# Will this change to a Trainium2 kernel pass its check?

The kernel runs 3 model parts in a row (gpt2xl, stablelm, starcoder3) on the 8 cores of one Trainium2 chip. It is written with Tile and Bass and kept as a source tree under src/, which a build step joins into one file. The check builds it, runs it in the instruction-level simulator with the race detector on, and compares the outputs with a reference. The source before the change passes.

## The change

~~~diff
--- a/src/chain.py
+++ b/src/chain.py
@@ -51,8 +51,7 @@
     yield Mark("up0")
     yield from s("down0", p.mlp[0].down(middle.finish.sum.turn_done))
     yield Mark("down0")
-    yield from pause(0.7 * SUM)
-    yield Until("half1")
+    yield from pause(SUM)
     yield Urgent(2)
     yield from s("norm2", middle.finish.add())
     p.finish2.residual(middle.finish.y)
--- a/src/filler.py
+++ b/src/filler.py
@@ -34,13 +34,10 @@
     projection = p.projection[1]
     yield Until("up0")
     k.stream.issue(*p.w2.rest_loads())
+    yield Until("down0")
     yield from s("mix1", attend.Mix(k, SECOND, heads, projection.place).run(lead=3))
-    yield Mark("mix1")
     yield Urgent(False)
-    yield Until("down0")
-    yield from s("proj1", projection.project(p.wo, range(2)))
-    yield Mark("half1")
-    yield from s("proj1", projection.project(p.wo, range(2, SECOND.turns)))
+    yield from s("proj1", projection.project(p.wo))
     yield Mark("parts1")
     yield Urgent(True)
     yield from pause(1.05 * SUM)
--- a/src/gpt2xl/mix.py
+++ b/src/gpt2xl/mix.py
@@ -18,10 +18,10 @@
         turns = self.chunk.turns
         out = self.mix[i][:].rearrange("p t (s q) -> p t s q", s=CORES)
         return out[:, :, :, first // turns : (first + count) // turns], source.rearrange(f"p s ({self.chunk.order}) -> p t s q", t=turns)
-    def project(self, w, turns=None):
+    def project(self, w):
         k, nc = self.k, self.k.nc
         pair, third = self.mix
-        for t in turns or range(self.chunk.turns):
+        for t in range(self.chunk.turns):
             for i in range(D // COL // 2):
                 banks = [k.arena.acc()[:, 0:COL] for _ in range(2)]
                 blocks = [slice((2 * i + x) * COL, (2 * i + x + 1) * COL) for x in range(2)]
~~~

## Review

The diff reorders the filler thread: the mix1 step now starts after Until("down0"), and the marks mix1 and half1 vanish, as does the chain's Until("half1"). The question of this read of src/filler.py is which steps stand around mix1 and proj1 and which other marks the filler waits for or sets.

~~~text
$ cat -n src/filler.py | sed -n '1,75p'
1	from src.common.exchange import EXCHANGE, SUM
2	from src.common.weave import Mark, Until, Urgent, pause
3	from src.gpt2xl import attend, qkv
4	from src.gpt2xl.config import CHUNKS, OWN_HEADS
5	from src.stablelm import load as load2
6	from src.starcoder3 import load as load3
7	from src.starcoder3.cache import Cache
8	from src import tail
9	_, SECOND = CHUNKS
10	def values(p):
11	    yield Until("queries")
12	    yield Urgent(-1)
13	    yield from p.scoped("qkv1", qkv.project_v(p.k, SECOND, p.att.v, p.norm1.columns, p.heads, p.k.nc.scalar.copy))
14	    yield Mark("values")
15	def run(p):
16	    k, s, small, heads, att = p.k, p.scoped, p.small, p.heads, p.att
17	    h = p.norm1.columns
18	    yield from pause(1.7 * EXCHANGE)
19	    yield Until("projected")
20	    order, maxima = s("order", p.norm1.order()), attend.Maxima(k, heads)
21	    for part in range(3):
22	        next(order)
23	        yield from s("qkv1", qkv.project_qk(k, SECOND, att.qk, h, heads, (part,)))
24	    yield from order
25	    yield Mark("queries")
26	    yield Urgent(True)
27	    yield from s("max1", maxima.scores(SECOND.tiles, range(OWN_HEADS)))
28	    yield 0, 1200
29	    yield from s("max1", maxima.turn())
30	    yield Until("values")
31	    yield Until("middle")
32	    p.w2 = load2.Weights(k)
33	    k.stream.issue(*p.w.down_loads(), *p.w2.main_loads(), after=p.norm2[0].wait)
34	    projection = p.projection[1]
35	    yield Until("up0")
36	    k.stream.issue(*p.w2.rest_loads())
37	    yield from s("mix1", attend.Mix(k, SECOND, heads, projection.place).run(lead=3))
38	    yield Mark("mix1")
39	    yield Urgent(False)
40	    yield Until("down0")
41	    yield from s("proj1", projection.project(p.wo, range(2)))
42	    yield Mark("half1")
43	    yield from s("proj1", projection.project(p.wo, range(2, SECOND.turns)))
44	    yield Mark("parts1")
45	    yield Urgent(True)
46	    yield from pause(1.05 * SUM)
47	    yield Until("own1")
48	    yield from s("proj1", projection.add(p.wo, p.own[1]))
49	    yield Until("norm2")
50	    p.middle.exchange.close()
51	    k.stream.issue(*p.w2.down_loads(), after=p.stable.wait)
52	    p.w3, p.cache = load3.Weights(k), Cache(k)
53	    end = p.tail = tail.Tail(p)
54	    end.exchange.open()
55	    yield from s("ln2_1", p.norm2[1].run(p.own[1].x1, small, end.exchange, end.h1))
56	    k.stream.issue(*p.small.last_loads(), end.new.bias_load())
57	    yield Mark("tail")
58	    yield Urgent(False)
59	    yield from pause(1.1 * EXCHANGE)
60	    yield Until("down2")
61	    yield from s("up1", p.mlp[1].up())
62	    yield Mark("up1")
63	    for piece in range(tail.PIECES):
64	        yield from s("down1", p.mlp[1].down(p.last_finish.sum.turn_done, True, range(piece, piece + 1)))
65	        yield Mark(f"piece{piece}")
66	def ends(p):
67	    yield Urgent(True)
68	    for piece in range(tail.PIECES):
69	        yield Until(f"piece{piece}")
70	        yield from pause(0.75 * SUM)
71	        yield from p.scoped("sum1", p.last_finish.add(piece))
72	        p.tail.exchange.send(p.tail.rows1[piece])
73	        p.last_finish.write(p.k.nc.sync, piece)
74	    yield Mark("rows")
~~~

The filler loads w2.rest_loads at up0, then runs mix1 now only after down0, and after proj1 adds with own1 and waits for norm2 at lines 47 to 49. The question of this read of src/chain.py is what the chain does between up0, down0, norm2 and the later steps, and which marks each of them needs.

~~~text
$ cat -n src/chain.py | sed -n '1,80p'
1	from src import tail
2	from src.common.exchange import EXCHANGE, SUM, Exchange
3	from src.common.weave import Mark, Until, Urgent, pause
4	from src.gpt2xl import attend, mlp, qkv
5	from src.gpt2xl.config import CHUNKS, HD, OWN_HEADS
6	from src.gpt2xl.finish import Finish
7	from src.stablelm import mlp as mlp2
8	from src.common.types import PARTS
9	FIRST, SECOND = CHUNKS
10	def run(p):
11	    k, s, small, heads, att = p.k, p.scoped, p.small, p.heads, p.att
12	    h = p.norm1.columns
13	    p.own_h = p.shared.columns(FIRST, p.norm1.hT)
14	    p.shared.masks.build()
15	    yield from s("qkv0", qkv.project_qk(k, FIRST, att.qk, h, heads))
16	    maxima = attend.Maxima(k, heads)
17	    yield from s("max0", maxima.scores(FIRST.tiles, range(OWN_HEADS)))
18	    yield from s("qkv0", qkv.project_v(k, FIRST, att.v, h, heads, k.nc.vector.tensor_copy))
19	    yield Urgent(True)
20	    projection = p.projection[0]
21	    projection.prepare()
22	    yield from s("max0", maxima.turn())
23	    yield from s("mix0", attend.Mix(k, FIRST, heads, projection.place).run(lead=2))
24	    yield Until("keys24")
25	    p.head.send(1)
26	    yield from s("proj0", projection.project(p.wo))
27	    yield Mark("projected")
28	    p.prepare()
29	    yield from s("own0", p.shared.queries(FIRST, p.own_h, att.shared_q))
30	    attend24 = s("own0", p.shared.attend(FIRST, projection.shared[HD:PARTS, :]))
31	    for _ in range(2):
32	        yield next(attend24)
33	    k.stream.issue(*p.w.up_loads(), small.later.load(), after=p.shared.newest)
34	    yield from attend24
35	    k.warm(5)
36	    yield Urgent(2)
37	    yield from s("proj0", projection.add(p.wo, p.own[0]))
38	    p.small.groups.flip()
39	    p.small.tails.flip()
40	    yield from s("ln2_0", p.norm2[0].run(p.own[0].x1, small, p.head, 2))
41	    p.head.close()
42	    p.mlp = [mlp.Mlp(k, c, p.w, n, p.small.later) for c, n in zip(CHUNKS, p.norm2)]
43	    middle = p.middle = Middle(p)
44	    middle.exchange.open()
45	    yield Mark("middle")
46	    yield Urgent(False)
47	    yield Until("queries")
48	    yield from pause(0.9 * EXCHANGE)
49	    p.small.later.flip()
50	    yield from s("up0", p.mlp[0].up())
51	    yield Mark("up0")
52	    yield from s("down0", p.mlp[0].down(middle.finish.sum.turn_done))
53	    yield Mark("down0")
54	    yield from pause(0.7 * SUM)
55	    yield Until("half1")
56	    yield Urgent(2)
57	    yield from s("norm2", middle.finish.add())
58	    p.finish2.residual(middle.finish.y)
59	    yield from s("norm2", p.stable.run(middle.finish.y, small, middle.exchange, middle.norm))
60	    yield Mark("norm2")
61	    yield Urgent(False)
62	    p.mlp2 = mlp2.Mlp(k, p.w2, p.stable)
63	    p.mlp2.prepare()
64	    yield from pause(EXCHANGE)
65	    k.warm(4)
66	    yield from s("gate2", p.mlp2.gate_up())
67	    yield Until("tail")
68	    kv, first, p.later_in3 = p.w3.in_loads()
69	    k.stream.issue(kv, first)
70	    p.norm3.clear()
71	    yield Mark("gate2")
72	    yield from s("down2", p.mlp2.down(p.finish2.sum.turn_done))
73	    yield from tail.run(p)
74	class Middle:
75	    def __init__(self, p):
76	        finish = self.finish = Finish(p.k, FIRST, p.own[0], p.w, p.small.rows3.ones)
77	        add = self.exchange = Exchange(p.k)
78	        for total, part in ((finish.sum, p.mlp[0].part), (p.projection[1].sum, p.projection[1].part)):
79	            total.join(add, *total.moves(part))
80	        self.norm = add.add(p.stable.moves())
~~~

src/filler.py showed that marks mix1 and half1 are set at lines 38 and 42. The question of this grep over src is which threads wait for each mark and whether any waits for mix1 or half1.

~~~text
$ grep -rnE 'Until|Mark\(|Urgent|mix1|half1|\.project\(' src
src/chain.py:3:from src.common.weave import Mark, Until, Urgent, pause
src/chain.py:19:    yield Urgent(True)
src/chain.py:24:    yield Until("keys24")
src/chain.py:26:    yield from s("proj0", projection.project(p.wo))
src/chain.py:27:    yield Mark("projected")
src/chain.py:36:    yield Urgent(2)
src/chain.py:45:    yield Mark("middle")
src/chain.py:46:    yield Urgent(False)
src/chain.py:47:    yield Until("queries")
src/chain.py:51:    yield Mark("up0")
src/chain.py:53:    yield Mark("down0")
src/chain.py:55:    yield Until("half1")
src/chain.py:56:    yield Urgent(2)
src/chain.py:60:    yield Mark("norm2")
src/chain.py:61:    yield Urgent(False)
src/chain.py:67:    yield Until("tail")
src/chain.py:71:    yield Mark("gate2")
src/beside.py:2:from src.common.weave import Mark, Until, Urgent, pause
src/beside.py:9:    yield from s("own1", p.shared.project(p.shared.own, p.norm1.own, p.att.shared))
src/beside.py:10:    yield from s("own0", p.shared.project(p.shared.kv[0], p.norm1.hT, p.att.shared))
src/beside.py:11:    yield Mark("keys24")
src/beside.py:12:    yield Until("projected")
src/beside.py:14:    yield Until("parts1")
src/beside.py:15:    yield Urgent(True)
src/beside.py:18:    yield Mark("own1")
src/beside.py:19:    yield Until("down2")
src/beside.py:21:    yield Until("h3")
src/beside.py:23:    yield Mark("keys")
src/filler.py:2:from src.common.weave import Mark, Until, Urgent, pause
src/filler.py:11:    yield Until("queries")
src/filler.py:12:    yield Urgent(-1)
src/filler.py:14:    yield Mark("values")
src/filler.py:19:    yield Until("projected")
src/filler.py:25:    yield Mark("queries")
src/filler.py:26:    yield Urgent(True)
src/filler.py:30:    yield Until("values")
src/filler.py:31:    yield Until("middle")
src/filler.py:35:    yield Until("up0")
src/filler.py:37:    yield from s("mix1", attend.Mix(k, SECOND, heads, projection.place).run(lead=3))
src/filler.py:38:    yield Mark("mix1")
(70 lines in all)
~~~

The chain holds down0, pause, Until("half1"), finish.add and stable.run; lines 76 to 80 put finish.sum, projection[1].sum and the norm moves into one Exchange. The first 40 lines of the grep show waits for half1 at src/chain.py:55, and were cut off before the weave definitions. The question here, from line 77, is whether the moves of one Exchange depend on a fixed order or share counts.

~~~text
$ cat -n src/common/exchange.py | sed -n '1,80p'
1	from src.common.types import CORES
2	GROUPS = [list(range(CORES))]
3	EXCHANGE = 10000
4	SUM = 9000
5	class Move:
6	    def __init__(self, form, out, src, pattern, **sizes):
7	        self.form, self.out, self.src, self.pattern = form, out, src, pattern
8	        self.sizes = dict(sizes)
9	        if form != "repeat":
10	            self.sizes["S"] = CORES
11	    def issue(self, cc, sem, done):
12	        form = {self.form: self.pattern}
13	        return cc.remote_dma_broadcast_einops(self.out, self.src, remote_sem=sem, local_sem=done, sizes=self.sizes or None, **form)
14	def gather(out, src, pattern, **sizes):
15	    return Move("repeat", out, src, pattern, **sizes)
16	def scatter(out, src, pattern, **sizes):
17	    return Move("rearrange", out, src, pattern, **sizes)
18	class Exchange:
19	    def __init__(self, k, *groups, stream=None):
20	        self.k, self.stream, self.groups = k, stream, []
21	        for moves in groups:
22	            self.add(moves)
23	    def add(self, moves):
24	        self.groups.append(list(moves))
25	        return len(self.groups) - 1
26	    def open(self):
27	        outs = [m.out for g in self.groups for m in g]
28	        self.block = self.k.tc.collective(replica_groups=GROUPS, shared_outs=outs, sems=2 * len(self.groups), stream=self.stream)
29	        self.cc = self.block.__enter__()
30	        self.arrived, self.done = self.cc.sems[: len(self.groups)], self.cc.sems[len(self.groups) :]
31	        self.totals, self.left = [0] * len(self.groups), [list(g) for g in self.groups]
32	        self.triggers = [[] for _ in self.groups]
33	        return self
34	    def push(self, group, count):
35	        for move in self.left[group][:count]:
36	            traced = self.k.nc.cur_bb.bb.instructions
37	            before = len(traced)
38	            self.totals[group] += move.issue(self.cc, self.arrived[group], self.done[group])
39	            self.triggers[group] += [one.name for one in traced[before:] if "RemoteDMABroadcast" in type(one).__name__]
40	        self.left[group] = self.left[group][count:]
41	    def read_on_arrival(self, group, reader):
42	        assert self.triggers[group]
43	        for name in self.triggers[group]:
44	            self.k.tc.declare_no_dep(reader.ins, name, reason="the arrivals cover this core's part")
45	    def send(self, group=0):
46	        self.push(group, len(self.left[group]))
47	        moves, each = self.groups[group], self.k.nc.gpsimd.remote_dma_broadcast_local_sem_inc
48	        self.cc.wait_inc(self.done[group], each * len(moves), acquire_for_writing=[m.src for m in moves])
49	        return self.cc.wait_inc(self.arrived[group], self.totals[group], acquire=[m.out for m in moves])
50	    def close(self):
51	        assert not any(self.left)
52	        for moves in self.groups:
53	            one = moves[0].src[tuple(slice(0, 1) for _ in moves[0].src.shape)]
54	            self.k.nc.gpsimd.tensor_copy(one, one)
55	        self.block.__exit__(None, None, None)
~~~

The diff drops the turns argument of project in src/gpt2xl/mix.py, which filler line 41 called with range(2). The question of this read is which tiles project and add take, on which engines they run, and where project sends its turns.

~~~text
$ cat -n src/gpt2xl/mix.py | sed -n '1,75p'
1	from src.common.sums import PartSum
2	from src.common.types import BF16, CORES, PARTS
3	from src.common.weave import pe
4	from src.gpt2xl.config import COL, D, HD
5	class Projection:
6	    def __init__(self, k, chunk):
7	        self.k, self.chunk = k, chunk
8	        tile = lambda name, shape: k.arena.tile(chunk.name(name), shape, BF16)
9	        self.mix = [tile(name, [PARTS, chunk.turns, PARTS]) for name in ("mix_pair", "mix_third")]
10	        self.shared = tile("mix_shared", [PARTS, chunk.n])
11	        self.part = tile("opart", [PARTS, chunk.turns, D])
12	        self.sum = PartSum(k, chunk.name("oparts"), chunk, D)
13	    def prepare(self):
14	        g = self.k.nc.gpsimd
15	        g.memset(self.shared[0:HD, :], 0.0)
16	        g.memset(self.shared[0:1, :], 1.0)
17	    def place(self, i, source, first, count):
18	        turns = self.chunk.turns
19	        out = self.mix[i][:].rearrange("p t (s q) -> p t s q", s=CORES)
20	        return out[:, :, :, first // turns : (first + count) // turns], source.rearrange(f"p s ({self.chunk.order}) -> p t s q", t=turns)
21	    def project(self, w, turns=None):
22	        k, nc = self.k, self.k.nc
23	        pair, third = self.mix
24	        for t in turns or range(self.chunk.turns):
25	            for i in range(D // COL // 2):
26	                banks = [k.arena.acc()[:, 0:COL] for _ in range(2)]
27	                blocks = [slice((2 * i + x) * COL, (2 * i + x + 1) * COL) for x in range(2)]
28	                for ps, cols in zip(banks, blocks):
29	                    nc.tensor.matmul(ps, pair[:, t, :], w.pair[:, cols], start=True, stop=False)
30	                for x, ps in enumerate(banks):
31	                    rows = slice(x * HD, (x + 1) * HD)
32	                    nc.tensor.matmul(ps, third[rows, t, :], w.third[rows, i, :], start=False, stop=True)
33	                for copy, ps, cols in zip((nc.vector.tensor_copy, nc.scalar.copy), banks, blocks):
34	                    copy(self.part[:, t, cols], ps)
35	                yield pe(COL, 3), 0
36	            yield from self.sum.turn_done(t)
37	    def add(self, w, own):
38	        c = self.chunk
39	        for piece in range(c.pieces):
40	            yield from self.sum.add(own.x1, own.x, COL, piece, lambda tokens, cols: (self.shared[:, tokens], w.shared[:, cols]))
~~~

Filler line 33 issues weight loads with after=p.norm2[0].wait and line 36 issues w2.rest_loads at up0, ahead of the moved mix1. The question of this grep is where plans and arenas are named, so that the memory of mix1 beside mlp[0].down can be followed.

~~~text
$ grep -rnE 'arena|plan\b|import .*[Pp]lan|class .*(Plan|Arena)|def (acc|place|run|prepare|scoped)|rest_loads|main_loads' src/gpt2xl
src/gpt2xl/mix.py:8:        tile = lambda name, shape: k.arena.tile(chunk.name(name), shape, BF16)
src/gpt2xl/mix.py:13:    def prepare(self):
src/gpt2xl/mix.py:17:    def place(self, i, source, first, count):
src/gpt2xl/mix.py:26:                banks = [k.arena.acc()[:, 0:COL] for _ in range(2)]
src/gpt2xl/norm2.py:9:        self.k, self.chunk, tile = k, chunk, k.arena.tile
src/gpt2xl/norm2.py:13:    def prepare(self):
src/gpt2xl/norm2.py:17:    def run(self, x1, small, exchange, group):
src/gpt2xl/norm2.py:19:        m = k.arena.tile("ln2_m", [PARTS, 2], F32)
src/gpt2xl/norm2.py:22:        stats = k.arena.tile("ln2", [PARTS, 4], F32)
src/gpt2xl/norm2.py:24:        rows = k.arena.tile("ln2_rows", [PARTS, 2 * COL], BF16)[:, 0 : chunk.width]
src/gpt2xl/norm2.py:38:            ps = k.arena.flip()
src/gpt2xl/norm2.py:41:            temp = k.arena.tile("ln2_temp", [PARTS, MAIN_KT, 32], F32)
src/gpt2xl/mlp.py:10:        self.hidden = k.arena.tile(chunk.name("hidden"), [PARTS, FULL + 1, chunk.tokens], BF16)
src/gpt2xl/mlp.py:11:        self.part = k.arena.tile(chunk.name("part"), [PARTS, chunk.turns, D], BF16)
src/gpt2xl/mlp.py:17:            ps = k.arena.acc()
src/gpt2xl/mlp.py:27:        ps, first, n, cores = k.arena.acc(), FULL * PARTS, self.chunk.tokens // quarters, CORES // quarters
src/gpt2xl/mlp.py:47:                banks = [k.arena.acc()[:, 0:COL] for _ in range(2)]
src/gpt2xl/shared.py:11:        self.tiles = [k.arena.tile(c.name("mask_own"), [c.n, c.tokens], BF16) for c in CHUNKS]
src/gpt2xl/shared.py:14:        tile = k.arena.tile
src/gpt2xl/shared.py:38:        tile = k.arena.tile
src/gpt2xl/shared.py:45:        out = self.k.arena.tile(c.name("own_h"), [PARTS, KT, c.n], BF16)
src/gpt2xl/shared.py:53:        ps = k.arena.acc()
src/gpt2xl/shared.py:58:        ps = k.arena.acc()
src/gpt2xl/shared.py:68:        ps = k.arena.flip()
src/gpt2xl/shared.py:74:        high = k.arena.tile("own_stats", [HD, 8], F32)
src/gpt2xl/shared.py:77:            ps = k.arena.acc()
src/gpt2xl/shared.py:86:        p = k.arena.tile("own_p", [HD, 768], BF16)
src/gpt2xl/shared.py:96:        ps = k.arena.flip()
src/gpt2xl/shared.py:99:        pt = k.arena.tile("own_pt", [PARTS, 6 * HD], BF16)
src/gpt2xl/shared.py:102:        ps = k.arena.acc()
src/gpt2xl/plan.py:1:from src.common.arena import Item
src/gpt2xl/finish.py:9:        self.y = k.arena.tile(chunk.name("y0"), [PARTS, chunk.width], BF16)
src/gpt2xl/attend.py:13:                    self.high[i] = k.arena.tile("high", [PARTS, OWN_HEADS, 2], F32)
src/gpt2xl/attend.py:16:                    ps = k.arena.acc()
src/gpt2xl/attend.py:23:                    low, pieces = k.arena.tile("low", [PARTS, 32], BF16), (n - 1) // WIDE + 1
src/gpt2xl/attend.py:29:        ps, first, n = k.arena.flip(), self.waiting[0][0] * PARTS, len(self.waiting) * PARTS
src/gpt2xl/attend.py:46:        ps = k.arena.flip(F32) if self.turn % 2 else k.arena.acc()
src/gpt2xl/attend.py:51:        p = k.arena.tile("prob", [PARTS, WIDE], BF16)
src/gpt2xl/attend.py:57:            self.out = self.k.arena.acc()[:, 0 : self.count * (HD + 2)].rearrange("p (t e) -> p t e", t=self.count)
src/gpt2xl/attend.py:65:            self.rows = k.arena.tile(("mix_rows_pair", "mix_rows_third")[h // 2], [PARTS, n, 2, HD], BF16)
(60 lines in all)
~~~

Each Exchange group has its own arrived and done semaphore, but project issues through sum.turn_done on a shared gpsimd path, and the tile places come from an arena. The grep pointed to src/gpt2xl/plan.py as the importer of Item. The question of this read is which tiles share bytes or steps with hidden, part, opart, mix and probability tiles.

~~~text
$ cat -n src/gpt2xl/plan.py | sed -n '1,80p'
1	from src.common.arena import Item
2	from src.common.types import BF16, CORES, F32, PARTS, WIDE
3	from src.gpt2xl.config import CHUNKS, COL, D, HD, KT, MAIN_KT, OWN_COLS, OWN_HEADS, T, UP, UP_TILES
4	def shared():
5	    out = [
6	        Item("ident", PARTS, BF16, "ln1", "end"),
7	        Item("pick16", 16, BF16, "ln1", "ln1"),
8	        Item("pickers", 4 * 32, BF16, "ln1", "out3"),
9	        Item("mask_qk", PARTS, BF16, "ln1", "att1"),
10	        Item("mask_kq", PARTS, BF16, "ln1", "att1"),
11	        Item("vec_first_rows", PARTS, BF16, "ln1", "ln1"),
12	        Item("vec_first", 30, F32, "ln1", "qkv1"),
13	        Item("same32", PARTS, F32, "ln1", "qkv1"),
14	        Item("same64", PARTS, F32, "ln1", "qkv1"),
15	        Item("x", D, BF16, "ln1", "ln1", bufs=2),
16	        Item("x_own1", D, BF16, "ln1", "ln1"),
17	        Item("ln1_n", D, BF16, "ln1", "qkv0", bufs=4),
18	        Item("ln1_temp", 8 * 64, F32, "ln1", "qkv0"),
19	        *[Item("ln1_" + n, w, F32, "ln1", "ln1", bufs=3) for n, w in (("bn", 24), ("mv", 3), ("power", 1))],
20	        Item("exponent", 1, F32, "ln1", "end"),
21	        Item("one", 1, F32, "ln1", "ln1"),
22	        Item("ln1_sums", 2, F32, "ln1", "ln1"),
23	        Item("hT0", KT * 256, BF16, "ln1", "qkv0"),
24	        Item("h1_every", KT * 512, BF16, "ln1", "qkv1"),
25	        Item("hT1", KT * 512, BF16, "qkv1", "up0"),
26	        Item("h1_own", KT * 64, BF16, "ln1", "qkv1"),
27	        Item("w_qk", KT * 2 * OWN_COLS, BF16, "ln1", "qkv1"),
28	        Item("w_shared", KT * PARTS, BF16, "ln1", "qkv1"),
29	        Item("w_shared_q", KT * HD, BF16, "ln1", "qkv1"),
30	        Item("w_v", KT * OWN_COLS, BF16, "ln1", "up0"),
31	        *[Item("own_" + n, w, F32, "ln1", "qkv1") for n, w in (("ranks", 8), ("rank", 1), ("row", 1), ("step", 2))],
32	        Item("shared_v", 6 * HD, BF16, "qkv0", "proj1"),
33	        Item("own_stats", 8, F32, "qkv1", "proj1"),
34	        Item("own_p", 768, BF16, "qkv1", "proj1"),
35	        Item("own_pt", 6 * HD, BF16, "qkv1", "proj1"),
36	        Item("own_kv1", CHUNKS[1].n, BF16, "qkv0", "qkv1"),
37	        Item("wo_pair", D, BF16, "ln1", "proj1"),
38	        Item("wo_third", D // 2, BF16, "ln1", "proj1"),
39	        Item("wo_shared", D, BF16, "ln1", "sum1"),
40	        Item("w_up_tail", UP, BF16, "qkv0", "up1"),
41	        Item("w_down_last", D // 2, BF16, "qkv0", "att3"),
42	        Item("b_down", D, BF16, "qkv0", "out3"),
43	        Item("v_ones", T // PARTS * OWN_HEADS * (HD + 2), BF16, "ln1", "att1"),
44	        Item("high", 2 * OWN_HEADS, F32, "qkv0", "att1", bufs=4),
45	        Item("low", 32, BF16, "qkv0", "att1", bufs=4),
46	        Item("prob", WIDE, BF16, "qkv0", "att1", bufs=4),
47	        Item("rec", 4, F32, "qkv0", "att1", bufs=4),
48	        Item("mix_rows_pair", 4 * 2 * HD, BF16, "qkv0", "att1"),
49	        Item("mix_rows_third", 4 * 2 * HD, BF16, "qkv0", "att1"),
50	        Item("ln2_m", 2, F32, "qkv1", "ln2_1", bufs=2),
51	        Item("ln2_bn", 12, F32, "qkv1", "ln2_1", bufs=2),
52	        Item("ln2", 4, F32, "qkv1", "ln2_1", bufs=2),
53	        Item("ln2_power", 1, F32, "qkv1", "ln2_1", bufs=2),
54	        Item("ln2_rows", 2 * COL, BF16, "qkv1", "ln2_1"),
55	        Item("ln2_temp", MAIN_KT * 32, F32, "qkv1", "ln2_1"),
56	    ]
57	    out += [Item(f"w_up{b}", 4 * UP, BF16, "qkv0", "up1") for b in range(3)]
58	    out += [Item(f"w_down{i}", 2 * D, BF16, "qkv0", "att3") for i in range(3)]
59	    return out + [Item("q_all", OWN_HEADS * T, BF16, "ln1", "att1"), *[Item(f"k{h}", T, BF16, "ln1", "att1") for h in range(OWN_HEADS)]]
60	LIVES = (
61	    (("qkv0", "qkv1"), "qkv1", ("qkv1", "proj1"), ("qkv1", "max1"), ("ln1", "up0"), ("up0", "att1"), ("att1", "proj1"), ("proj1", "att3"), "ln1", ("max1", "proj1")),
62	    (("att1", "proj1"), "sum1", ("sum1", "out3"), ("proj1", "down2"), ("max1", "up1"), ("up1", "att3"), ("up1", "out3"), ("att3", "out3"), "max1", ("ln2_1", "out3")),
63	)
64	def of_chunk(c, proj, summed, x1, own, every, hidden, part, y0, oparts, parts):
65	    n = c.n
66	    rows = [
67	        ("avg", PARTS, F32, "ln1", own[1]), ("xg_own", c.width, BF16, "ln1", summed), ("x1", c.width, F32, *x1),
68	        ("mix_shared", n, BF16, "ln1", summed), ("mask_own", c.tokens, BF16, "ln1", "proj1"), ("own_keys", c.tokens, F32, "ln1", "qkv0"),
69	        ("own_query", 1, F32, "ln1", "qkv0"), ("own_q", n, BF16, "qkv0", "proj1"),
70	        ("all_kv", CORES * n, BF16, "ln1", "proj1"), ("own_h", KT * n, BF16, "ln1", "qkv1"), ("h2_own", KT * n, BF16, *own),
71	        ("h2", CORES * KT * n, BF16, *every), ("tails", PARTS, BF16, "ln1", own[1]), ("pick_tails", n, BF16, "ln1", own[1]), ("hidden", len(UP_TILES) * c.tokens, BF16, *hidden),
72	        ("part", c.turns * D, BF16, *part), ("y0", c.width, BF16, *y0), ("parts", c.turns * D, BF16, *parts),
73	    ]
74	    rows += [(name, c.turns * PARTS, BF16, "ln1", proj[1]) for name in ("mix_pair", "mix_third")]
75	    rows += [("opart", c.turns * D, BF16, *proj), ("oparts", c.turns * D, BF16, oparts, summed)]
76	    return [Item(c.name(name), *rest) for name, *rest in rows]
77	def items():
78	    return shared() + [item for c, lives in zip(CHUNKS, LIVES) for item in of_chunk(c, *lives)]
~~~

The import in src/gpt2xl/plan.py:1 names src.common.arena. The question of this read is how the arena turns the steps named in the plan into offsets, and whether a tile of a later step may lie on one still in use.

~~~text
$ cat -n src/common/arena.py | sed -n '1,80p'
1	from random import Random
2	from src.common.types import BANK, BF16, F32, PARTS, size_of
3	from src.phases import INDEX
4	LIMIT = 207 * 1024
5	class Item:
6	    def __init__(self, name, elements, dtype, first, last, bufs=1):
7	        self.name, self.bufs = name, bufs
8	        self.each = (elements * size_of(dtype) + 31) // 32 * 32
9	        self.nbytes = self.each * bufs
10	        self.first, self.last = INDEX[first], INDEX[last]
11	def meet(a, b):
12	    return a.first <= b.last and b.first <= a.last
13	def first_fit(items):
14	    offsets, done, height = {}, [], 0
15	    for it in items:
16	        at = 0
17	        for other in sorted((o for o in done if meet(o, it)), key=lambda o: offsets[o.name]):
18	            if at + it.nbytes <= offsets[other.name]:
19	                break
20	            at = max(at, offsets[other.name] + other.nbytes)
21	        offsets[it.name] = at
22	        height = max(height, at + it.nbytes)
23	        done.append(it)
24	    return height, offsets
25	def place(items):
26	    items, noise, lowest = sorted(items, key=lambda i: i.name), Random(1), None
27	    for attempt in range(400):
28	        weight = (1, 2, 4, 8, 16, 64)[attempt % 6]
29	        spread = 0.0 if attempt < 6 else 0.4
30	        keys = {i.name: -(i.last - i.first + weight) * i.nbytes * (1 + spread * noise.random()) for i in items}
31	        height, offsets = first_fit(sorted(items, key=lambda i: (keys[i.name], i.name)))
32	        if height <= LIMIT:
33	            return offsets
34	        lowest = min(lowest or height, height)
35	    raise AssertionError(f"the plan needs {lowest} bytes a partition")
36	class Arena:
37	    def __init__(self, tc, stack, items):
38	        self.items = {i.name: i for i in items}
39	        assert len(self.items) == len(items)
40	        self.offsets = place(items)
41	        self.pool = stack.enter_context(tc.sbuf_pool(name="arena", bufs=1))
42	        self.psum = stack.enter_context(tc.psum_pool(name="psum", bufs=2))
43	    def tile(self, name, shape, dtype):
44	        item, elements = self.items[name], 1
45	        for d in shape[1:]:
46	            elements *= d
47	        used = (elements * size_of(dtype) + 31) // 32 * 32
48	        assert used == item.each or (used < item.each and item.bufs == 1), (name, shape)
49	        return self.pool.tile(list(shape), dtype, name=name, tag=name, bufs=item.bufs, offset=self.offsets[name])
50	    def acc(self, dtype=F32):
51	        return self.psum.tile([PARTS, BANK // size_of(dtype)], dtype, name="acc", tag="acc", bufs=6)
52	    def flip(self, dtype=BF16):
53	        return self.psum.tile([PARTS, BANK // size_of(dtype)], dtype, name="flip" + str(size_of(dtype)), tag="flip", bufs=2)
~~~

The plan fixes places by step: q_all, k tiles, prob, rec, mix_rows and chunk 0 hidden end at att1, while y0 of chunk 0 begins at proj1, so bytes may be shared. Until("half1") kept the chain's later part behind mix1. The question of this read, from the import in src/filler.py:2, is how threads are ordered by pause, Until and Urgent.

~~~text
$ cat -n src/common/weave.py | sed -n '1,80p'
1	CLOCK = 1.95
2	def pe(columns, count=1):
3	    return count * max(columns / CLOCK, 30)
4	class Mark:
5	    def __init__(self, name):
6	        self.name = name
7	class Until(Mark):
8	    pass
9	class Urgent:
10	    def __init__(self, level):
11	        self.level = int(level)
12	def run(*stages):
13	    for stage in stages:
14	        for _ in stage:
15	            pass
16	def pause(wait):
17	    yield 0, wait
18	def turn(thread, marks):
19	    while True:
20	        step = next(thread["stage"], None)
21	        if step is None:
22	            thread["done"] = True
23	            return None
24	        if isinstance(step, Until):
25	            if step.name not in marks:
26	                thread["until"] = step.name
27	                return None
28	        elif isinstance(step, Mark):
29	            marks.add(step.name)
30	        elif isinstance(step, Urgent):
31	            thread["level"] = step.level
32	        else:
33	            return step
34	def interleave(*threads):
35	    now, marks = 0, set()
36	    state = [dict(stage=t, ready=0, until=None, level=0, done=False) for t in threads]
37	    while state:
38	        free = [s for s in state if s["until"] is None or s["until"] in marks]
39	        assert free, [s["until"] for s in state]
40	        ready = [s for s in free if s["ready"] <= now]
41	        if not ready:
42	            now = min(s["ready"] for s in free)
43	            continue
44	        pick = max(ready, key=lambda s: s["level"])
45	        pick["until"] = None
46	        step = turn(pick, marks)
47	        if pick["done"]:
48	            state.remove(pick)
49	        elif step:
50	            now += step[0]
51	            pick["ready"] = now + step[1]
52	    return now
~~~

interleave advances now by step[0], delays only the yielding thread by step[1], and pause blocks nothing else, so in the new order only 9000 units separate down0 from the chain's norm2. The question of this read is what costs Mix yields during mix1, and when it takes and last reads q_all, k tiles, prob and rows (grep showed src/gpt2xl/attend.py:46 to 65).

~~~text
$ cat -n src/gpt2xl/attend.py | sed -n '34,110p'
34	        nc.scalar.copy(even, ps[0:32, 0:n].unsqueeze(1).to_broadcast([32, 2, n]))
35	        nc.vector.tensor_copy(heads.q[1][heads.max_rows(1, 32), first : first + n], ps[0:32, 0:n])
36	        yield pe(PARTS, n // PARTS), 0
37	class Mix:
38	    def __init__(self, k, chunk, heads, place):
39	        self.k, self.chunk, self.heads, self.place = k, chunk, heads, place
40	        self.last, self.turn, self.count = chunk.tiles[-1], 0, len(chunk.tiles)
41	    def scores(self, h, j):
42	        k, nc, c, chunk, heads = self.k, self.k.nc, self.k.consts, self.chunk, self.heads
43	        q0 = max(chunk.start, j * PARTS)
44	        n = chunk.end - q0
45	        diagonal = j * PARTS >= chunk.start
46	        ps = k.arena.flip(F32) if self.turn % 2 else k.arena.acc()
47	        self.turn += 1
48	        nc.tensor.matmul(ps[:, :n], heads.k[h][:, j * PARTS : (j + 1) * PARTS], heads.q[h][:, q0 : chunk.end], start=True, stop=not diagonal)
49	        if diagonal:
50	            nc.tensor.matmul(ps[:, :PARTS], c.ident[:], c.mask_kq[:], start=False, stop=True)
51	        p = k.arena.tile("prob", [PARTS, WIDE], BF16)
52	        nc.scalar.activation(p[:, :n], ps[:, :n], ACT.Exp, scale=SCALE)
53	        return p, q0, n
54	    def values(self, h, j, p, q0):
55	        tiles = self.chunk.tiles
56	        if j == 0:
57	            self.out = self.k.arena.acc()[:, 0 : self.count * (HD + 2)].rearrange("p (t e) -> p t e", t=self.count)
58	        for i in tiles:
59	            if i >= j:
60	                at, start, stop = i * PARTS - q0, j == 0 and i == tiles[0], j == i == tiles[-1]
61	                self.k.nc.tensor.matmul(self.out[:, i - tiles[0], 0 : HD + 1], p[:, at : at + PARTS], self.heads.v[:, j, h, 0 : HD + 1], start=start, stop=stop)
62	    def normalize(self, h):
63	        k, nc, n = self.k, self.k.nc, self.count
64	        if h != 1:
65	            self.rows = k.arena.tile(("mix_rows_pair", "mix_rows_third")[h // 2], [PARTS, n, 2, HD], BF16)
66	        rec = k.arena.tile("rec", [PARTS, n], F32)
67	        nc.vector.reciprocal(rec[:], self.out[:, :, HD])
68	        out = self.rows[:] if h == 2 else self.rows[:, :, h : h + 1, :]
69	        spread = lambda ap: ap.to_broadcast(list(out.shape))
70	        nc.vector.tensor_tensor(out, spread(self.out[:, :, 0:HD].unsqueeze(2)), spread(rec[:].unsqueeze(2).unsqueeze(3)), ALU.mult)
71	    def finish(self, part, rows):
72	        k, nc, chunk = self.k, self.k.nc, self.chunk
73	        ps = k.arena.flip()
74	        for t in range(self.count):
75	            nc.tensor.transpose(ps[:, t * PARTS : (t + 1) * PARTS], rows[:, t].rearrange("p h e -> p (h e)"), k.consts.ident[:])
76	        at = 0
77	        for first, _, count in chunk.ranges:
78	            source = ps[:, at : at + CORES * count].rearrange("p (s j) -> p s j", s=CORES)
79	            (nc.scalar.copy if part else nc.vector.tensor_copy)(*self.place(part, source, first, count))
80	            at += CORES * count
81	    def run(self, lead=1):
82	        steps = [(h, j) for h in range(OWN_HEADS) for j in range(self.last + 1)]
83	        yield 0, 800
84	        ahead, due = [self.scores(*step) for step in steps[:lead]], []
85	        yield pe(WIDE), 0
86	        for i, (h, j) in enumerate(steps):
87	            if i + lead < len(steps):
88	                ahead.append(self.scores(*steps[i + lead]))
89	            p, q0, n = ahead.pop(0)
90	            yield pe(n), 350 + 0.35 * n
91	            self.values(h, j, p, q0)
92	            if j == self.last:
93	                self.normalize(h)
94	                if h >= OWN_HEADS - 2:
95	                    due.append((h - OWN_HEADS + 2, self.rows, i + 1))
96	            yield pe(n), 0
97	            last = i == len(steps) - 1
98	            while due and (due[0][2] <= i or last):
99	                part, ready, _ = due.pop(0)
100	                if part:
101	                    yield 0, 800
102	                self.finish(part, ready)
103	                yield pe(PARTS, self.count), 0
~~~

With the 9000 pause from src/common/exchange.py:4, Mix.run's yields at lines 83 to 103 look longer over its heads and tiles, so norm2 may be taken up inside mix1. The question of this grep, from the step names in src/gpt2xl/plan.py, is the order of the steps.

~~~text
$ grep -rnE '"proj1", ?"|INDEX|"norm2"|"y0"|^T,? |^T =|OWN_HEADS.*=|CHUNKS.*=|Finish\(|(stablelm|finish|sums)[a-z0-9_/]*\.py:.*tile|def (add|residual|scoped)\(|= ?k?\.?arena.tile\("(y|s_|ln|stable|x)|^ORDER|self\.stable|p\.stable|p\.finish2' src
src/chain.py:57:    yield from s("norm2", middle.finish.add())
src/chain.py:58:    p.finish2.residual(middle.finish.y)
src/chain.py:59:    yield from s("norm2", p.stable.run(middle.finish.y, small, middle.exchange, middle.norm))
src/chain.py:60:    yield Mark("norm2")
src/chain.py:62:    p.mlp2 = mlp2.Mlp(k, p.w2, p.stable)
src/chain.py:72:    yield from s("down2", p.mlp2.down(p.finish2.sum.turn_done))
src/chain.py:76:        finish = self.finish = Finish(p.k, FIRST, p.own[0], p.w, p.small.rows3.ones)
src/chain.py:80:        self.norm = add.add(p.stable.moves())
src/filler.py:49:    yield Until("norm2")
src/filler.py:51:    k.stream.issue(*p.w2.down_loads(), after=p.stable.wait)
src/tail.py:17:        finish = p.last_finish = Finish(k, CHUNKS[1], p.own[1], p.w, p.small.rows3.ones)
src/tail.py:19:        p.finish2.sum.join(add, *p.finish2.sum.moves(p.mlp2.part))
src/tail.py:20:        p.finish2.sum.prepare()
src/tail.py:23:            add.add(m) for m in (p.norm2[1].moves(), p.norm3.moves(), p.finish2.store(), p.middle.finish.store(), *map(finish.store, range(PIECES)))
src/tail.py:32:    yield from s("norm3", p.finish2.add())
src/tail.py:33:    k.stream.issue(p.later_in3, *p.cache.key_loads(), after=p.finish2.sum.wait)
src/tail.py:34:    yield from s("norm3", p.norm3.run(p.finish2.y, small))
src/tail.py:44:    p.residual3.widen(p.finish2.every)
src/tail.py:48:    p.finish2.write(k.nc.sync)
src/common/sums.py:25:    def add(self, out, more):
src/common/sums.py:49:    def add(self, out, more, columns, piece, term):
src/common/arena.py:3:from src.phases import INDEX
src/common/arena.py:10:        self.first, self.last = INDEX[first], INDEX[last]
src/common/vectors.py:6:    def add(self, key, *sources):
src/common/vectors.py:47:    def add(self, key, vector):
src/common/exchange.py:23:    def add(self, moves):
src/phases.py:1:ORDER = (
src/phases.py:2:    "ln1", "qkv0", "qkv1", "max1", "up0", "att1", "proj1", "sum1", "ln2_1", "gate2", "down2", "up1", "norm3", "down1b",
src/phases.py:5:INDEX = {name: i for i, name in enumerate(ORDER)}
src/program.py:18:    def scoped(self, name, stage):
src/program.py:68:        self.stable = NormStable(k)
src/program.py:70:        for n in (*self.norm2, self.stable, self.norm3):
src/gpt2xl/mix.py:37:    def add(self, w, own):
src/gpt2xl/config.py:2:T, D, FF = 768, 1600, 6400
src/gpt2xl/config.py:8:OWN_HEADS = 3
src/gpt2xl/config.py:34:CHUNKS = (
src/gpt2xl/norm2.py:19:        m = k.arena.tile("ln2_m", [PARTS, 2], F32)
src/gpt2xl/norm2.py:22:        stats = k.arena.tile("ln2", [PARTS, 4], F32)
src/gpt2xl/norm2.py:24:        rows = k.arena.tile("ln2_rows", [PARTS, 2 * COL], BF16)[:, 0 : chunk.width]
src/gpt2xl/norm2.py:41:            temp = k.arena.tile("ln2_temp", [PARTS, MAIN_KT, 32], F32)
(53 lines in all)
~~~

src/phases.py:2 puts proj1 right after att1; OWN_HEADS is 3 and T is 768; the cut list did not show the stablelm items or whether Finish takes y early. The question of this grep, from p.stable.run in src/chain.py:59, is which src/stablelm items begin at proj1 and where its normalisation takes its tiles.

~~~text
$ grep -rnE 'Item\(|"proj1"|\("norm_|class NormStable|tile\(|def (run|moves|prepare)' src/stablelm
src/stablelm/norm.py:10:        self.own = tile("h2s_own", [PARTS, MAIN_KT + 1, OWN], BF16)
src/stablelm/norm.py:11:        self.h = tile("h2s", [PARTS, CORES, MAIN_KT + 1, OWN], BF16)
src/stablelm/norm.py:13:    def prepare(self):
src/stablelm/norm.py:17:    def run(self, y0, small, exchange, group):
src/stablelm/norm.py:19:        a, b = tile("n2_a", [PARTS, 2], F32), tile("n2_b", [PARTS, 2], F32)
src/stablelm/norm.py:23:        stats = tile("n2_stats", [PARTS, 4], F32)
src/stablelm/norm.py:25:        rows = tile("n2_rows", [PARTS, PREV_COL], BF16)
src/stablelm/norm.py:42:        temp = lambda n: k.arena.tile("n2_temp", [PARTS, 12, OWN], F32)[:, 0:n, :]
src/stablelm/norm.py:46:    def moves(self):
src/stablelm/mlp.py:8:        self.hidden = k.arena.tile("hidden2", [PARTS, TILES + 1, T], BF16)
src/stablelm/mlp.py:9:        self.part = k.arena.tile("part2", [PARTS, CORES, BLOCKS_OUT, OWN], BF16)
src/stablelm/mlp.py:10:    def prepare(self):
src/stablelm/mlp.py:14:        t = k.arena.tile("tanh2", [PARTS, T], F32)
src/stablelm/mlp.py:15:        s = k.arena.tile("silu2", [PARTS, T], F32)
src/stablelm/plan.py:6:        Item("avg2_a", PARTS, F32, "ln1", "ln2_1"),
src/stablelm/plan.py:7:        Item("avg2_b", PARTS, F32, "ln1", "ln2_1"),
src/stablelm/plan.py:8:        Item("x2", COL, BF16, "ln1", "down1b"),
src/stablelm/plan.py:9:        Item("n2_rows", PREV_COL, BF16, "att1", "ln2_1"),
src/stablelm/plan.py:10:        Item("n2_temp", 12 * OWN, F32, "att1", "ln2_1"),
src/stablelm/plan.py:11:        Item("h2s_own", (MAIN_KT + 1) * OWN, BF16, "att1", "gate2"),
src/stablelm/plan.py:12:        Item("h2s", CORES * (MAIN_KT + 1) * OWN, BF16, "max1", "gate2"),
src/stablelm/plan.py:13:        Item("n2_tails", PARTS, BF16, "ln1", "ln2_1"),
src/stablelm/plan.py:14:        Item("pick_n2_tails", SLOT, BF16, "ln1", "ln2_1"),
src/stablelm/plan.py:15:        Item("w_in2_dup", 3 * 2 * HID, BF16, "att1", "gate2"),
src/stablelm/plan.py:16:        Item("w_in2_mixed", 2 * HID, BF16, "att1", "gate2"),
src/stablelm/plan.py:17:        Item("tanh2", T, F32, "ln2_1", "gate2", bufs=2),
src/stablelm/plan.py:18:        Item("silu2", T, F32, "ln2_1", "gate2", bufs=2),
src/stablelm/plan.py:19:        Item("hidden2", (TILES + 1) * T, BF16, "proj1", "down2"),
src/stablelm/plan.py:20:        Item("part2", CORES * BLOCKS_OUT * OWN, BF16, "gate2", "norm3"),
src/stablelm/plan.py:21:        Item("parts2", CORES * BLOCKS_OUT * OWN + 8, BF16, "ln2_1", "norm3"),
src/stablelm/plan.py:22:        Item("y1", COL, BF16, "down2", "att3"),
src/stablelm/plan.py:24:    out += [Item(f"w_in2_{b}", 4 * 2 * HID, BF16, ("up0", "up0", "att1")[b], "gate2") for b in range(3)]
src/stablelm/plan.py:25:    out += [Item(f"w_down2_{i}", 3 * D, BF16, "sum1", "down2") for i in range(2)]
src/stablelm/plan.py:26:    return out + [Item("n2_" + n, s, F32, "att1", "ln2_1") for n, s in (("bn", 12), ("a", 2), ("b", 2), ("stats", 4), ("stats_power", 1))]
src/stablelm/finish.py:8:        self.x = tile("x2", [PARTS, COL], BF16)
src/stablelm/finish.py:10:        self.y = tile("y1", [PARTS, COL], BF16)
src/stablelm/finish.py:11:    def prepare(self):
src/stablelm/load.py:15:        self.main = [self.k.arena.tile(f"w_in2_{b}", [PARTS, 4, 2, HID], BF16) for b in range(BLOCKS)]
src/stablelm/load.py:22:        self.dup = tile("w_in2_dup", [PARTS, 3, 2, HID], BF16)
src/stablelm/load.py:23:        self.mixed = tile("w_in2_mixed", [PARTS, 2, HID], BF16)
(41 lines in all)
~~~

The grep showed hidden2 planned from proj1 (src/stablelm/plan.py:19) and taken in the Mlp constructor (src/stablelm/mlp.py:8), while the norm tiles begin at att1 or earlier. Whether y0 is taken early stays open, as do the computed offsets. The question for the check is whether hidden2 or another later tile now waits for mix1's inputs, which later instructions still read.

## Verdict

1. The change starts mix1 after down0 instead of up0, and removes half1, which held norm2 until mix1 and two turns of proj1 had been emitted.
2. src/common/weave.py:45-51: a pause delays one thread, so norm2 may start 9000 units after down0. Mix.run has 3 heads times j = 0 to last. If the chunk has four tiles ending at 5 (likely), a step with n = 512 costs 262 + 529 + 262 = 1053, and a head about 5260. Mix1's heads then take about 16000, beyond 9000.
3. Norm2 has Urgent(2) over mix1's 1, so src/chain.py:57-63 likely enters the middle of mix1, and p.mlp2 is built and prepared there.
4. Memory, the heaviest risk: q_all, k, prob and mix_rows end at att1 (src/gpt2xl/plan.py:46-49, 59); hidden2 begins at proj1 (src/stablelm/plan.py:19). src/common/arena.py:11-24 permits them the same bytes. Tile slots of hidden2 then wait for tiles that mix1 still reads later in the same order. Offsets were not computed, so this is open and likely fires. y0 also begins at proj1; where it is first written was not read.
5. Norm tiles begin at att1 or earlier and cannot share with mix1's tiles: closed.
6. Exchange: each group has its own semaphores (src/common/exchange.py:28-30), closed for counts; PartSum's queue order was not read, open.
7. PSUM: self.out stays in acc over a whole head while norm2 may take banks; open.

Forecast: deadlock.

## The check

~~~text
tile_stack_gpt2xl_stablelm_starcoder3.py: 47 modules, 2295 lines
E   concourse.bass_interp.DeadlockException: Deadlock detected!
E   Tile rec_1835 (needed by I-1836, InstReciprocal from src/gpt2xl/attend.py:67) is waiting for a slot of tag 'rec' (without tag= or offset=, a tile's tag is its name) of pool 'arena' (bufs=4); live tiles on the bytes of that tag's free slots: y00_1105.
E   If tiles on the same bytes must be live at the same time, give one of them other bytes, for example with offset= or a larger ring window.
Core 0 deadlocked waiting for tile slot rec_1835 (space=SB, bytes=4096, tag=Some("rec_arena_95")) in I-1836
(cores stuck: [0]; every core's waits and its program are in check.log)
1 failed
~~~

## Finding the cause

The check found a build deadlock: tile rec_1835 at src/gpt2xl/attend.py:67 waits for bytes on which y00_1105 is live. The verdict's heaviest risk named hidden2 and left y0 open; the message names y0 of chunk 0. The question of this grep is where Finish takes y and which code last uses it.

~~~text
$ grep -rnE '"y0"|self\.y\b|finish\.y\b|def (store|write|residual|add|turn_done)' src
src/starcoder3/out.py:25:        self.k, self.y = k, k.arena.tile("y2_own", [PARTS, OUT_COL], BF16)
src/starcoder3/out.py:27:        self.moves = [gather(self.every[:, :, :], self.y[:], "R (g s) w -> S s R (g w)", g=4)]
src/starcoder3/out.py:28:    def write(self, queue):
src/chain.py:57:    p.finish2.residual(middle.finish.y)
src/chain.py:58:    yield from s("norm2", p.stable.run(middle.finish.y, small, middle.exchange, middle.norm))
src/common/sums.py:7:    def turn_done(self, t, piece=0):
src/common/sums.py:25:    def add(self, out, more):
src/common/sums.py:49:    def add(self, out, more, columns, piece, term):
src/common/vectors.py:6:    def add(self, key, *sources):
src/common/vectors.py:13:    def add_all(self, key, vector, length):
src/common/vectors.py:47:    def add(self, key, vector):
src/common/exchange.py:23:    def add(self, moves):
src/gpt2xl/mix.py:37:    def add(self, w, own):
src/gpt2xl/plan.py:72:        ("part", c.turns * D, BF16, *part), ("y0", c.width, BF16, *y0), ("parts", c.turns * D, BF16, *parts),
src/gpt2xl/finish.py:9:        self.y = k.arena.tile(chunk.name("y0"), [PARTS, chunk.width], BF16)
src/gpt2xl/finish.py:10:    def add(self, piece=0):
src/gpt2xl/finish.py:11:        yield from self.sum.add(self.y, self.own.x1, COL, piece, lambda tokens, cols: (self.ones[:, tokens], self.bias[:, cols]))
src/gpt2xl/finish.py:12:    def store(self, piece=0):
src/gpt2xl/finish.py:17:        return [gather(every[:, :, :, :].rearrange("r j g w -> r j (g w)"), self.y[:, cols], "R (g j) w -> S R j (g w)", g=chunk.groups)]
src/gpt2xl/finish.py:18:    def write(self, queue, piece=0):
src/stablelm/finish.py:10:        self.y = tile("y1", [PARTS, COL], BF16)
src/stablelm/finish.py:13:    def residual(self, y):
src/stablelm/finish.py:20:    def add(self):
src/stablelm/finish.py:21:        yield from self.sum.add(self.y, self.x)
src/stablelm/finish.py:22:    def store(self):
src/stablelm/finish.py:24:        return [gather(self.every[:, :, :], self.y[:], "R (g j) w -> S R j (g w)", g=4)]
src/stablelm/finish.py:25:    def write(self, queue):
~~~

The same message comes from the scheduler at the build. The question of this grep in check.log is which instructions and tiles the log ties to y00_1105 and rec_1835.

~~~text
$ grep -rnE 'y00_1105|rec_1835' check.log
12099:Core 0 deadlocked waiting for tile slot rec_1835 (space=SB, bytes=4096, tag=Some("rec_arena_95")) in instruction I-1836
12640:E   Tile rec_1835 (needed by I-1836, InstReciprocal from src/gpt2xl/attend.py:67) is waiting for a slot of tag 'rec' (without tag= or offset=, a tile's tag is its name) of pool 'arena' (bufs=4); live tiles on the bytes of that tag's free slots: y00_1105.
~~~

The wait at half1 also held the later chain steps until two turns of proj1 had been emitted. The question of this read of src/beside.py is what stands between parts1 and own1, since items ending at proj1 or sum1 could meet the chain's gate2 tiles that begin at ln2_1.

~~~text
$ cat -n src/beside.py | sed -n '1,30p'
1	from src.common.exchange import EXCHANGE
2	from src.common.weave import Mark, Until, Urgent, pause
3	from src.gpt2xl.config import CHUNKS, HD
4	from src.common.types import PARTS
5	FIRST, SECOND = CHUNKS
6	def run(p):
7	    k, s = p.k, p.scoped
8	    yield from pause(8500)
9	    yield from s("own1", p.shared.project(p.shared.own, p.norm1.own, p.att.shared))
10	    yield from s("own0", p.shared.project(p.shared.kv[0], p.norm1.hT, p.att.shared))
11	    yield Mark("keys24")
12	    yield Until("projected")
13	    yield from s("own1", p.shared.queries(SECOND, p.norm1.own, p.att.shared_q))
14	    yield Until("parts1")
15	    yield Urgent(True)
16	    k.warm(3)
17	    yield from s("own1", p.shared.attend(SECOND, p.projection[1].shared[HD:PARTS, :]))
18	    yield Mark("own1")
19	    yield Until("down2")
20	    p.small.flip_last()
21	    yield Until("h3")
22	    yield from s("keys", p.cache.turn())
23	    yield Mark("keys")
~~~

The look at src/chain.py:66 showed gate2 after a pause of EXCHANGE. The question of this read of src/stablelm/mlp.py is when hidden2, tanh2 and silu2 are taken.

~~~text
$ cat -n src/stablelm/mlp.py | sed -n '1,45p'
1	from src.common.matmul import product
2	from src.common.types import ACT, ALU, BF16, CORES, F32, PARTS
3	from src.common.weave import pe
4	from src.stablelm.config import BLOCKS_OUT, HALF, HID, MAIN_KT, OWN, T, TILES, TURNS
5	class Mlp:
6	    def __init__(self, k, w, norm):
7	        self.k, self.w, self.norm = k, w, norm
8	        self.hidden = k.arena.tile("hidden2", [PARTS, TILES + 1, T], BF16)
9	        self.part = k.arena.tile("part2", [PARTS, CORES, BLOCKS_OUT, OWN], BF16)
10	    def prepare(self):
11	        self.k.nc.gpsimd.memset(self.hidden[HALF:PARTS, TILES, :], 0.0)
12	    def gated(self, m, gate, up, rows, shift):
13	        k, nc = self.k, self.k.nc
14	        t = k.arena.tile("tanh2", [PARTS, T], F32)
15	        s = k.arena.tile("silu2", [PARTS, T], F32)
16	        nc.scalar.activation(t[rows, :], gate, ACT.Tanh, scale=0.5)
17	        nc.vector.scalar_tensor_tensor(s[shift, :], t[rows, :], 1.0, gate, op0=ALU.add, op1=ALU.mult)
18	        nc.vector.scalar_tensor_tensor(self.hidden[rows, m, :], s[shift, :], 0.5, up, op0=ALU.mult, op1=ALU.mult)
19	    def gate_up(self):
20	        k, nc = self.k, self.k.nc
21	        kts = range(MAIN_KT + 1)
22	        for m in range(TILES):
23	            ps = k.arena.acc()
24	            cols = slice(m * PARTS, (m + 1) * PARTS)
25	            for i in range(2):
26	                yield from product(k, ps[:, i * T : (i + 1) * T], [(self.w.rows(kt, i, cols), self.norm.moving(kt)) for kt in kts], 8)
27	            every = slice(0, PARTS)
28	            self.gated(m, ps[:, 0:T], ps[:, T : 2 * T], every, every)
29	        ps = k.arena.acc()
30	        low, high, cols = slice(0, HALF), slice(HALF, PARTS), slice(TILES * PARTS, HID)
31	        for kt in kts:
32	            for i, rows in enumerate((low, high)):
33	                nc.tensor.matmul(ps[rows, 0:T], self.w.rows(kt, i, cols), self.norm.moving(kt), start=kt == 0, stop=kt == MAIN_KT)
34	        yield 1.2 * pe(T, MAIN_KT + 1), 0
35	        self.gated(TILES, ps[low, 0:T], ps[high, 0:T], low, high)
36	    def down(self, done):
37	        k, nc, rows = self.k, self.k.nc, range(TILES + 1)
38	        for b in range(0, BLOCKS_OUT, 2):
39	            ps = k.arena.acc()
40	            for i in range(2):
41	                cols = slice((b + i) * PARTS, (b + i + 1) * PARTS)
42	                yield from product(k, ps[:, i * T : (i + 1) * T], [(self.w.down[m // 3][:, m % 3, cols], self.hidden[:, m, :]) for m in rows], 6)
43	            out = self.part[:, :, b : b + 2, :].rearrange("p s c n -> p c s n")
44	            copy = nc.scalar.copy if b % 4 else nc.vector.tensor_copy
45	            copy(out, ps[:, 0 : 2 * T].rearrange("p (c s n) -> p c s n", c=2, s=CORES))
~~~

The looks showed y taken in Finish at src/gpt2xl/finish.py:9 and filled by finish.add in norm2, and log line 12640 places the stuck Reciprocal at src/gpt2xl/attend.py:67, in Mix. Src/beside.py:14-18 runs own1 after parts1. The question of this try is whether holding norm2 for the end of mix1 suffices, or whether tanh2, planned from ln2_1, then meets tiles ending at proj1 or sum1.

The message names rec_1835, needed by the Reciprocal at src/gpt2xl/attend.py:67 inside mix1, and y00_1105, live on the bytes of a free slot of rec. src/gpt2xl/plan.py:47 ends rec at att1, and LIVES starts y0 of chunk 0 at proj1, so the two may share bytes once mix1 is over. The change removed Until("half1") from src/chain.py and moved mix1 behind down0, leaving a pause of SUM, 9000, as the spacing. Mix.run takes longer than that over its three heads, so finish.add in norm2 writes y0 before the last reciprocals of mix1. y0, planned until att3, then lives on past mix1, and rec never gets its bytes. The removal of the wait at half1, which stood after mix1, set this off.

~~~diff
--- a/src/chain.py
+++ b/src/chain.py
@@ -52,6 +52,7 @@
     yield from s("down0", p.mlp[0].down(middle.finish.sum.turn_done))
     yield Mark("down0")
     yield from pause(SUM)
+    yield Until("mix1")
     yield Urgent(2)
     yield from s("norm2", middle.finish.add())
     p.finish2.residual(middle.finish.y)
--- a/src/filler.py
+++ b/src/filler.py
@@ -36,6 +36,7 @@
     k.stream.issue(*p.w2.rest_loads())
     yield Until("down0")
     yield from s("mix1", attend.Mix(k, SECOND, heads, projection.place).run(lead=3))
+    yield Mark("mix1")
     yield Urgent(False)
     yield from s("proj1", projection.project(p.wo))
     yield Mark("parts1")
~~~

The deadlock on rec_1835 should go, since y0 is first written after the whole of mix1 has been emitted. The build likely completes and the outputs likely match; the remaining risk is that gate2 takes tanh2 before the filler's proj1 sum has finished with tiles that end at sum1.

~~~text
tile_stack_gpt2xl_stablelm_starcoder3.py: 47 modules, 2297 lines
Relative error of output 0 in the simulator: 4.043e-03
Relative error of output 1 in the simulator: 5.678e-03
Relative error of output 2 in the simulator: 6.284e-03
1 passed
~~~

The fix was run again with one part left out at a time (lines of the changed kernel):
- src/chain.py:55: needed; without it: E   concourse.bass_interp.DeadlockException: Deadlock detected!
- src/filler.py:39: needed; without it: E   AssertionError: ['mix1', 'norm2', 'down2', 'piece0']

## Why

src/gpt2xl/plan.py ends rec at att1 and begins y0 of chunk 0 at proj1, so src/common/arena.py may give both the same bytes. The change moved mix1 behind down0 and removed Until("half1") from src/chain.py, leaving a pause of SUM before norm2, whose finish.add writes y0. The build then deadlocked: rec_1835, needed by the reciprocal at src/gpt2xl/attend.py:67, waited on bytes where y00_1105 was live. With mix1 marked and awaited before norm2 the check passed; without that wait it deadlocked again, though the printed line names no tile. No run removed the wait with mix1 left at up0, so the two edits are not isolated.

Before the change and in the version that passed, norm2 awaited a mark set after mix1; a pause alone failed.

Read before the verdict: src/filler.py:1-75, src/chain.py:1-80, src/common/exchange.py:1-80, src/gpt2xl/mix.py:1-75, src/gpt2xl/plan.py:1-80, src/common/arena.py:1-80, src/common/weave.py:1-80, src/gpt2xl/attend.py:34-110.
